# Will this change to a Trainium2 kernel pass its check?

The kernel runs 3 model parts in a row (bitnet, griffin, tinyllama) on the 8 cores of one Trainium2 chip. It is written with Tile and Bass and kept as a source tree under src/, which a build step joins into one file. The check builds it, runs it in the instruction-level simulator with the race detector on, and compares the outputs with a reference. The source before the change passes.

## The change

~~~diff
--- a/src/common/exchange.py
+++ b/src/common/exchange.py
@@ -28,6 +28,14 @@
         return sent
     def gather(self, every, mine, after=None):
         return self.send(every, mine, "R p f -> S p R f", after)
+    def scatter(self, every, mine, after=None):
+        sem = self.free.pop(0)
+        inc = self.cc.remote_dma_broadcast_einops(every, mine, remote_sem=sem, rearrange="R p S f -> S p R f")
+        if after is not None:
+            wait_for(self.tc, self.cc.last_trigger, after, "the landing bytes are free")
+        sent = self.cc.last_trigger
+        self.cc.wait_inc(sem, inc, acquire=[every])
+        return sent
     def stack(self, every, mine, after=None):
         return self.send(every, mine, "R p f -> S (R p) f", after)
 
--- a/src/griffin/down.py
+++ b/src/griffin/down.py
@@ -1,22 +1,29 @@
 from src.common.dims import ALU, CORES, P
 from src.common.matmul import Sum, Turns
-from src.griffin.config import FF_BLOCKS, T, TH, slot, tokens
-from src.griffin.up import hidden, landing
-def run(k, h, ready):
+from src.griffin.config import FF_BLOCKS, OWN_H, T, TH, slot, tokens
+from src.griffin.up import hidden
+def landing(k, h):
+    return k.ex.view("ex_a", OWN_H, h * CORES * OWN_H)
+def project(k, h):
     nc, ar = k.nc, k.ar
-    hid = landing(k, h)
-    ps = [ar.bank(f"g_down{h}", j, (P, TH), k.f32) for j in range(2)]
-    sums = [Sum(nc, p[:], CORES * FF_BLOCKS) for p in ps]
-    def part(i, j):
-        return [(ar.sb("g_wd")[:, FF_BLOCKS * r + i, j * P : j * P + P], hid[:, r, hidden(i)]) for r in range(CORES)]
-    for blocks in ((0, 1), (2, 3)):
-        for j in range(2):
-            for i in blocks:
-                sums[j].add(part(i, j))
-            if 3 in blocks:
-                y, x2 = ar.sb("g_y")[:, j * T : j * T + T][:, tokens(h)], ar.sb("g_x2")[:, slot(h)][:, j * TH : (j + 1) * TH]
-                nc.vector.tensor_tensor(y, ps[j][:], x2, ALU.add)
-                ready(k, j)
+    hid, mine = ar.sb(f"g_hid{h}"), ar.sb(f"g_part{h}")
+    for n in range(4):
+        ps = ar.bank(f"g_down{h}", n, (P, 4, TH), k.f32)
+        for i in range(4):
+            at = (4 * n + i) * P
+            Sum(nc, ps[:, i, :], FF_BLOCKS).add([(ar.sb("g_wd")[:, c, at : at + P], hid[:, hidden(c)]) for c in range(FF_BLOCKS)])
+        (nc.scalar.copy if n % 2 else nc.vector.tensor_copy)(mine[:, 2 * n : 2 * n + 2, :], ps[:].rearrange("p (s j) t -> p s (j t)", j=2))
+    k.marks[f"y1_{h}"] = k.ex.scatter(landing(k, h), mine[:])
+def collect(k, h, ready):
+    nc, ar = k.nc, k.ar
+    got = landing(k, h)
+    for j in range(2):
+        at = slice(j * TH, (j + 1) * TH)
+        ps = ar.bank("g_sum", 2 * h + j, (P, TH), k.f32)
+        Sum(nc, ps[:], CORES).add([(ar.sb("ident")[:], got[:, r, at]) for r in range(CORES)])
+        y = ar.sb("g_y")[:, j * T : j * T + T][:, tokens(h)]
+        nc.vector.tensor_tensor(y, ps[:], ar.sb("g_x2")[:, slot(h)][:, at], ALU.add)
+        ready(k, j)
 def rows(k, h):
     ar = k.ar
     ps = Turns(k.nc, ar, "g_rows").bank((P, 2 * P))
--- a/src/griffin/plan.py
+++ b/src/griffin/plan.py
@@ -1,7 +1,7 @@
 from src.common.arena import Item
 from src.common.dims import BF, CORES, F32, P
 from src.common.stages import B_DOWN, B_UP, G_DOWN, G_GATE, G_OUT, G_PROJ, G_UP, T_OUT
-from src.griffin.config import CHUNKS, FF_BLOCKS, FF_OWN, OWN, T, TAPS, TH
+from src.griffin.config import CHUNKS, D, FF_BLOCKS, FF_OWN, OWN, OWN_H, T, TAPS, TH
 ITEMS = [
     Item("g_wu", (P, CHUNKS, 256), BF, B_UP, G_PROJ),
     Item("g_wy", (P, CHUNKS, 256), BF, B_UP, G_PROJ),
@@ -10,7 +10,7 @@
     Item("g_wo", (P, CHUNKS, 256), BF, B_UP, G_OUT),
     Item("g_wg", (P, CHUNKS, FF_OWN), BF, B_DOWN, G_UP),
     Item("g_wm", (P, CHUNKS, FF_OWN), BF, B_DOWN, G_UP),
-    Item("g_wd", (P, CORES * FF_BLOCKS, 256), BF, B_DOWN, G_DOWN),
+    Item("g_wd", (P, FF_BLOCKS, D), BF, B_DOWN, G_DOWN),
     Item("g_col", (P, 32), F32, B_DOWN, G_DOWN),
     Item("g_xg", (P, OWN), BF, B_DOWN, G_PROJ),
     Item("g_sq", (P, OWN), BF, B_DOWN, G_OUT),
@@ -29,6 +29,8 @@
     Item("g_mix", (P, OWN), BF, G_GATE, G_OUT),
     Item("g_x2", (P, OWN), F32, G_OUT, G_DOWN),
     Item("g_x2g", (P, OWN), BF, G_OUT, G_UP),
+    Item("g_part0", (P, CORES, OWN_H), BF, G_UP, G_DOWN),
+    Item("g_part1", (P, CORES, OWN_H), BF, G_UP, G_DOWN),
     Item("g_hid0", (P, FF_BLOCKS * TH), BF, G_UP, G_DOWN),
     Item("g_hid1", (P, FF_BLOCKS * TH), BF, G_UP, G_DOWN),
     Item("g_y", (P, OWN), BF, G_DOWN, T_OUT),
@@ -37,6 +39,6 @@
 BANKS = {
     "g_stat": (5,), "g_conv": (5, 1), "g_proj0": (0, 1, 2, 3), "g_proj1": (4, 6, 7, 0),
     "g_gates0": (0, 1, 6, 7), "g_gates1": (2, 3, 4, 0), "g_out0": (1, 6), "g_out1": (2, 3),
-    "g_up0": (0, 1, 2, 3), "g_up1": (4, 6, 7, 0), "g_down0": (1, 2), "g_down1": (3, 5), "g_rows": (4,),
+    "g_up0": (0, 1, 2, 3), "g_up1": (4, 6, 7, 0), "g_down0": (1, 2), "g_down1": (3, 5), "g_sum": (0, 4, 6, 7), "g_rows": (4,),
 }
 
--- a/src/griffin/up.py
+++ b/src/griffin/up.py
@@ -4,8 +4,6 @@
 from src.griffin.proj import landed, sums
 def hidden(j):
     return slice(j * TH, (j + 1) * TH)
-def landing(k, h):
-    return k.ex.view("ex_a", FF_BLOCKS * TH) if h else k.ex.view("ex_b", FF_BLOCKS * TH, 4096)
 def run(k, h):
     ar, held = k.ar, []
     acts = landed(k.ex.view("ex_b", OWN), h)
@@ -25,7 +23,4 @@
         act = op("act", lambda e: e.activation(t[0][:], t[0][:], ACT.Gelu_apprx_tanh), gate)
         op("dve", lambda e: e.tensor_tensor(hid[:, hidden(j)], t[0][:], t[1][:], ALU.mult), up, act)
     k.chain.run([*t, rstd, hid, *ps], body)
-    if j % 2:
-        at = slice(hidden(j - 1).start, hidden(j).stop)
-        k.marks["hidb"] = k.ex.gather(landing(k, h)[:, :, at], hid[:, at])
 
--- a/src/main.py
+++ b/src/main.py
@@ -19,7 +19,8 @@
 def input_shard_spec():
     return {
         **{f"bitnet_w_{w}": (None, EIGHT) for w in ("k", "v", "gate", "up")},
-        **{f"griffin_{w}": (None, EIGHT) for w in ("taps", "w_y", "w_u", "w_r", "w_i", "w_o", "w_mgate", "w_mup", "w_mdown")},
+        **{f"griffin_{w}": (None, EIGHT) for w in ("taps", "w_y", "w_u", "w_r", "w_i", "w_o", "w_mgate", "w_mup")},
+        "griffin_w_mdown": (EIGHT, None),
         **{f"griffin_{v}": (EIGHT,) for v in ("g_a", "b_y", "b_u", "rate", "b_r", "b_i", "b_o", "g_m")},
         "tinyllama_g_a": (EIGHT,),
         "tinyllama_w_o": (None, EIGHT),
--- a/src/schedule.py
+++ b/src/schedule.py
@@ -73,7 +73,7 @@
     tables_of_all(k)
     down.run(k, enter.ready)
     k.nc.scalar.preload_act_table(ACT.Gelu_apprx_tanh)
-    consts.warm(k.nc, k.ar, "warm0", 12)
+    consts.warm(k.nc, k.ar, "warm0", 8)
 def griffin(k):
     for h in range(2):
         proj.run(k, h)
@@ -83,20 +83,20 @@
         gates.run(k, h)
     k.stream.run("g_wm", "g_wd", after="g_0")
     for h in range(2):
-        cache.turn_keys(k, range(4 * h, 4 * h + 4))
         if h == 0:
             consts.warm(k.nc, k.ar, "warm0", 10)
         g_out.run(k, h)
-    cache.turn_keys(k, range(8, 12))
+    cache.turn_keys(k)
     k.stream.run("t_wk1", "t_wv", "t_wq", "t_v", after="x2b_0")
     down.rows(k)
     down.send(k)
     for h in range(2):
         g_up.run(k, h)
+        g_down.project(k, h)
     t_load.double_keys(k)
-    g_down.run(k, 0, lambda k, j: None)
+    g_down.collect(k, 0, lambda k, j: None)
     g_down.rows(k, 0)
-    g_down.run(k, 1, t_enter.ready)
+    g_down.collect(k, 1, t_enter.ready)
     k.stream.run("t_wo", after="y1")
     k.sinks[0].store(k.outs[0])
     k.nc.scalar.preload_act_table(ACT.Exp)
~~~

## Review

The diff adds scatter to src/common/exchange.py and sends partial sums with after left at None. This look, taken from that hunk, asks how send, view and the free semaphore list work, and what after guards.

~~~text
$ cat -n src/common/exchange.py | sed -n '1,60p'
1	from src.common.arena import Item
2	from src.common.dims import BF, CORES, F32, GROUPS, P
3	from src.common.order import wait_for
4	from src.common.stages import LAST, LOAD
5	SENDS = 40
6	BUFFERS = {"ex_a": (P, 9216, BF), "ex_b": (P, 9216, BF), "ex_t": (48, 2560, BF), "ex_p0": (CORES, 320, F32), "ex_p1": (CORES, 512, F32)}
7	ITEMS = [Item(n, (p, c), t, LOAD, LAST) for n, (p, c, t) in BUFFERS.items()]
8	class Exchange:
9	    def __init__(self, tc, stack, arena):
10	        self.tc, self.scope, self.ar = tc, stack, arena
11	        self.bufs = [arena.sb(n)[:] for n in BUFFERS]
12	    def claim(self, buf):
13	        self.bufs.append(buf)
14	    def open(self):
15	        self.cc = self.scope.enter_context(self.tc.collective(replica_groups=GROUPS, shared_outs=self.bufs, sems=SENDS))
16	        self.free = list(self.cc.sems)
17	    def view(self, name, width, at=0, rows=None):
18	        buf = self.ar.sb(name)
19	        n = buf.shape[0] if rows is None else rows
20	        return buf[:n, at : at + CORES * width].rearrange("p (r f) -> p r f", r=CORES)
21	    def send(self, every, mine, pattern, after=None):
22	        sem = self.free.pop(0)
23	        inc = self.cc.remote_dma_broadcast_einops(every, mine, remote_sem=sem, repeat=pattern)
24	        if after is not None:
25	            wait_for(self.tc, self.cc.last_trigger, after, "the landing bytes are free")
26	        sent = self.cc.last_trigger
27	        self.cc.wait_inc(sem, inc, acquire=[every])
28	        return sent
29	    def gather(self, every, mine, after=None):
30	        return self.send(every, mine, "R p f -> S p R f", after)
31	    def stack(self, every, mine, after=None):
32	        return self.send(every, mine, "R p f -> S (R p) f", after)
~~~

The lines of src/common/exchange.py show that each send takes one semaphore of its own, that ex_a is 9216 columns wide, and that after is the explicit wait for free landing bytes. Scatter is called without it. This look asks which sends and views use ex_a, ex_b and their marks across src/.

~~~text
$ grep -rnE 'ex_a|ex_b|ex\.(gather|stack|send|view|claim)|marks|OWN_H|landing\(' src
src/griffin/gates.py:12:    sums(k, f"g_gates{h}", blocks, landed(k.ex.view("ex_b", OWN, 4096), h), leave)
src/griffin/gates.py:37:        k.marks[f"g_{h}"] = k.ex.gather(k.ex.view("ex_a", OWN)[:, :, slot(h)], mine)
src/griffin/down.py:7:    hid = landing(k, h)
src/griffin/proj.py:16:    every = k.ex.view("ex_b", OWN)
src/griffin/proj.py:57:    k.marks[f"u_{h}"] = k.ex.gather(k.ex.view("ex_b", OWN, 4096)[:, :, slot(h)], mine)
src/griffin/config.py:5:OWN_H = 2 * TH
src/griffin/config.py:14:    return slice(h * OWN_H, (h + 1) * OWN_H)
src/griffin/enter.py:14:    k.ex.stack(ar.sb("ex_p1")[:, at], part)
src/griffin/enter.py:15:    k.marks["y0"] = k.ex.gather(k.ex.view("ex_b", OWN)[:, :, at], ar.sb("g_xg")[:, at])
src/griffin/up.py:7:def landing(k, h):
src/griffin/up.py:8:    return k.ex.view("ex_a", FF_BLOCKS * TH) if h else k.ex.view("ex_b", FF_BLOCKS * TH, 4096)
src/griffin/up.py:11:    acts = landed(k.ex.view("ex_b", OWN), h)
src/griffin/up.py:30:        k.marks["hidb"] = k.ex.gather(landing(k, h)[:, :, at], hid[:, at])
src/griffin/out.py:16:            k.marks[f"x2b_{h}"] = k.ex.gather(k.ex.view("ex_b", OWN)[:, :, slot(h)], mine)
src/griffin/out.py:19:    sums(k, f"g_out{h}", blocks, landed(k.ex.view("ex_a", OWN), h), leave)
src/griffin/out.py:22:    k.ex.stack(ar.sb("ex_p0")[:, tokens(h)], part)
src/common/rank0.py:15:        k.ex.claim(self.rows[:, :])
src/common/rank0.py:33:                wait_for(k.tc, copy, k.marks[after], "the exchange goes first")
src/common/kit.py:22:        self.marks = {}
src/common/stream.py:33:            wait_for(tc, section, self.k.marks[after], "the exchange goes first")
src/common/exchange.py:6:BUFFERS = {"ex_a": (P, 9216, BF), "ex_b": (P, 9216, BF), "ex_t": (48, 2560, BF), "ex_p0": (CORES, 320, F32), "ex_p1": (CORES, 512, F32)}
src/tinyllama/enter.py:12:        k.marks["y1"] = k.ex.gather(k.ex.view("ex_b", 2 * B), ar.sb("t_xg")[:].rearrange("p j b -> p (j b)"))
src/tinyllama/enter.py:15:        k.ex.stack(ar.sb("ex_p1")[:, :B], ar.sb("t_part")[:])
src/tinyllama/enter.py:19:    every = k.ex.view("ex_b", 2 * B).rearrange("p r (j b) -> p (r j) b", j=2)
src/tinyllama/out.py:7:    k.ex.gather(k.ex.view("ex_b", 4 * NB, MIX_AT), k.ar.sb("t_mixT")[:].rearrange("p m b -> p (m b)"))
src/tinyllama/out.py:10:    mix = k.ex.view("ex_b", 4 * NB, MIX_AT)
src/tinyllama/out.py:18:    k.ex.gather(k.ex.view("ex_b", 2 * B, OUT_AT), y[:].rearrange("p j b -> p (j b)"))
src/tinyllama/out.py:21:    got = k.ex.view("ex_b", 2 * B, OUT_AT)
src/bitnet/down.py:8:    hid, tail = k.ex.view("ex_a", FF_BLOCKS * T), k.ex.view("ex_t", T, rows=FF_TAIL)
src/bitnet/up.py:27:    acts = moving(k.ex.view("ex_b", OWN))
src/bitnet/up.py:28:    landing = k.ex.view("ex_a", FF_BLOCKS * T)
src/bitnet/up.py:48:    k.ex.gather(k.ex.view("ex_t", T, rows=FF_TAIL), ar.sb("b_hidt")[:])
src/bitnet/up.py:52:    k.marks[f"hid_{j}"] = k.ex.gather(landing[:, :, j * T : (j + 1) * T], hid)
src/bitnet/attend.py:73:            k.marks["mix"] = k.ex.gather(k.ex.view("ex_a", OWN)[:, :, PARTS[j]], k.ar.sb("b_mix")[:, PARTS[j]])
src/bitnet/qkv.py:13:    k.marks["kv"] = k.ex.gather(k.ex.view("ex_b", 6 * KV_OWN), own[:].rearrange("p b n -> p (b n)"))
src/bitnet/qkv.py:16:    got = k.ex.view("ex_b", 6 * KV_OWN).rearrange("p r (b s n) -> p b r s n", b=3, s=2)
src/bitnet/out.py:11:    every = k.ex.view("ex_a", OWN)
src/bitnet/out.py:13:    landing = k.ex.view("ex_b", OWN)
src/bitnet/out.py:18:        k.marks[f"x2_{j}"] = k.ex.gather(landing[:, :, PARTS[j]], x2g[j])
src/bitnet/out.py:31:    k.ex.stack(ar.sb("ex_p0")[:, :T], ar.sb("b_part")[:])
~~~

The grep shows ex_a at offset 0 holding the g_0 and g_1 landings of gates.py:37, read at src/griffin/out.py:19, and scatter of half 0 now lands at offset 0 of ex_a where ex_b at 4096 was used. The hazards are remote readers of half 1 of ex_a when scatter 0 lands, banks, arena bytes and late streams. What does out.py wait on and send?

~~~text
$ cat -n src/griffin/out.py | sed -n '1,40p'
1	from src.bitnet.blocks import parts
2	from src.common import norms
3	from src.common.dims import ACT, ALU
4	from src.griffin.config import D, EPS, OWN, TH, slot, tokens
5	from src.griffin.proj import landed, sums
6	def run(k, h):
7	    nc, ar = k.nc, k.ar
8	    y, mine = parts(ar.sb("b_y")), ar.sb("g_x2g")[:, slot(h)]
9	    sq = [ar.sb("g_sq")[:, slot(h)][:, j * TH : (j + 1) * TH] for j in range(2)]
10	    def leave(j, ps):
11	        at = slice(j * TH, (j + 1) * TH)
12	        x2 = ar.sb("g_x2")[:, slot(h)][:, at]
13	        nc.vector.scalar_tensor_tensor(x2, ps[:], k.cols.col("g_b_o", j), y[j][:, tokens(h)], ALU.add, ALU.add)
14	        nc.vector.tensor_scalar(mine[:, at], x2, k.cols.col("g_g_m", j), None, ALU.mult)
15	        if j == 1:
16	            k.marks[f"x2b_{h}"] = k.ex.gather(k.ex.view("ex_b", OWN)[:, :, slot(h)], mine)
17	        nc.scalar.activation(sq[j], x2, ACT.Square)
18	    blocks = [(ar.sb("g_wo"), j) for j in range(2)]
19	    sums(k, f"g_out{h}", blocks, landed(k.ex.view("ex_a", OWN), h), leave)
20	    part = ar.sb("g_part")[:, tokens(h)]
21	    norms.partial_sums(nc, ar, part, sq, "g_stat")
22	    k.ex.stack(ar.sb("ex_p0")[:, tokens(h)], part)
23	def rstd_sum(k, h):
24	    at = 18 + h
25	    norms.rstd_sum(k.nc, k.ar, [k.ar.sb("ex_p0")[:, tokens(h)]], k.ar.sb("g_col")[:, at : at + 1], TH, D, EPS, "g_stat")
26	def rstd_spread(k, h):
27	    at = 18 + h
28	    norms.rstd_spread(k.nc, k.ar, k.ar.sb(f"g_rstd{h}"), k.ar.sb("g_col")[:, at : at + 1], TH, "g_stat")
~~~

The same grep left open how src/griffin/up.py orders its reads and what it needs from other cores before g_hid0 exists, which decides when scatter 0 can start. This look asks which landings and statistics the body of up.run consumes, per half.

~~~text
$ cat -n src/griffin/up.py | sed -n '1,31p'
1	from src.common.dims import ACT, ALU
2	from src.griffin.config import FF_BLOCKS, OWN, TH
3	from src.griffin.out import rstd_spread, rstd_sum
4	from src.griffin.proj import landed, sums
5	def hidden(j):
6	    return slice(j * TH, (j + 1) * TH)
7	def landing(k, h):
8	    return k.ex.view("ex_a", FF_BLOCKS * TH) if h else k.ex.view("ex_b", FF_BLOCKS * TH, 4096)
9	def run(k, h):
10	    ar, held = k.ar, []
11	    acts = landed(k.ex.view("ex_b", OWN), h)
12	    for j in range(FF_BLOCKS):
13	        sums(k, f"g_up{h}", [(ar.sb(w), j) for w in ("g_wg", "g_wm")], acts, lambda i, ps: held.append(ps), 2 * j)
14	        if j == 0:
15	            rstd_sum(k, h)
16	            continue
17	        if j == 1:
18	            rstd_spread(k, h)
19	            pair(k, h, 0, held[:2])
20	        pair(k, h, j, held[-2:])
21	def pair(k, h, j, ps):
22	    t, rstd, hid = [k.ar.next("g_tmp") for _ in range(2)], k.ar.sb(f"g_rstd{h}"), k.ar.sb(f"g_hid{h}")
23	    def body(op):
24	        gate, up = (op("dve", lambda e, i=i: e.tensor_tensor(t[i][:], ps[i][:], rstd[:], ALU.mult)) for i in range(2))
25	        act = op("act", lambda e: e.activation(t[0][:], t[0][:], ACT.Gelu_apprx_tanh), gate)
26	        op("dve", lambda e: e.tensor_tensor(hid[:, hidden(j)], t[0][:], t[1][:], ALU.mult), up, act)
27	    k.chain.run([*t, rstd, hid, *ps], body)
28	    if j % 2:
29	        at = slice(hidden(j - 1).start, hidden(j).stop)
30	        k.marks["hidb"] = k.ex.gather(landing(k, h)[:, :, at], hid[:, at])
~~~

out.py:16 sends x2b_h and line 22 stacks statistics after the ex_a reads of half h; up.py:11-18 takes only half h of each. Thus data alone ties scatter 0 to half 0, while line 19 of out.py for half 1 on another core may still read. Does wait_inc order the trigger?

~~~text
$ grep -rnE 'def (wait_inc|remote_dma_broadcast|remote_dma_broadcast_einops|collective|wait_for|_wait)|last_trigger|class .*Collective|shared_outs' lib/concourse
(library or docs, not printed)
~~~

The grep in lib/ pointed to lib/concourse/tile.py, class TileCollectiveContext at 603, with wait_inc at 727 and remote_dma_broadcast_einops at 952. This look asks what the class documentation says orders a send after earlier waits.

~~~text
$ cat -n lib/concourse/tile.py | sed -n '608,687p'
(library or docs, not printed)
~~~

This look asks where a plain wait_inc stands against a later send of the same collective, from line 727.

~~~text
$ cat -n lib/concourse/tile.py | sed -n '727,804p'
(library or docs, not printed)
~~~

The wait_inc text shows that, on one of the collective's own semaphores (not a kept one) and without block_collective, the marker executes nothing itself; this core's later accesses of the buffers in acquire still wait for the arrivals. Scatter 0 does not touch ex_b, where x2b_1 lands. What remains is instruction order before scatter 0. From the schedule hunk: what stands between g_out of half 1 and project of half 0?

~~~text
$ cat -n src/schedule.py | sed -n '66,125p'
66	    later_columns(k)
67	    up.pack_tails(k)
68	    consts.warm(k.nc, k.ar, "warm4", 6)
69	    up.run(k)
70	    k.stream.run("g_wu", "g_wy", after="hid_1")
71	    k.stream.run("g_wr", "g_wi", "g_wo", after="hid_2")
72	    k.cols.turn("rows", "g_stat")
73	    tables_of_all(k)
74	    down.run(k, enter.ready)
75	    k.nc.scalar.preload_act_table(ACT.Gelu_apprx_tanh)
76	    consts.warm(k.nc, k.ar, "warm0", 12)
77	def griffin(k):
78	    for h in range(2):
79	        proj.run(k, h)
80	    k.nc.scalar.preload_act_table(ACT.Exp)
81	    k.stream.run("t_k", "g_wg", after="u_1")
82	    for h in range(2):
83	        gates.run(k, h)
84	    k.stream.run("g_wm", "g_wd", after="g_0")
85	    for h in range(2):
86	        cache.turn_keys(k, range(4 * h, 4 * h + 4))
87	        if h == 0:
88	            consts.warm(k.nc, k.ar, "warm0", 10)
89	        g_out.run(k, h)
90	    cache.turn_keys(k, range(8, 12))
91	    k.stream.run("t_wk1", "t_wv", "t_wq", "t_v", after="x2b_0")
92	    down.rows(k)
93	    down.send(k)
94	    for h in range(2):
95	        g_up.run(k, h)
96	    t_load.double_keys(k)
97	    g_down.run(k, 0, lambda k, j: None)
98	    g_down.rows(k, 0)
99	    g_down.run(k, 1, t_enter.ready)
100	    k.stream.run("t_wo", after="y1")
101	    k.sinks[0].store(k.outs[0])
102	    k.nc.scalar.preload_act_table(ACT.Exp)
103	def tinyllama(k):
104	    consts.warm(k.nc, k.ar, "warm7", 10)
105	    t_enter.mine(k)
106	    g_down.rows(k, 1)
107	    g_down.send(k)
108	    t_enter.rstd(k)
109	    t_qkv.queries(k)
110	    t_qkv.keys(k)
111	    t_qkv.values(k)
112	    k.sinks[1].store(k.outs[1])
113	    t_attend.run(k)
114	    t_out.send_mix(k)
115	    consts.warm(k.nc, k.ar, "warm7", 8)
116	    t_out.project(k)
117	    t_out.finish(k)
118	def run(k):
119	    with k.tc.manual_schedule():
120	        bitnet(k)
121	        griffin(k)
122	        tinyllama(k)
~~~

The wait_inc result left open whether Tile keeps the traced order on one engine, since a matmul of up half 1 ahead of project half 0 would wait for x2b_1 from every core. This look asks how src/ sets the scheduler, and who names hidb.

~~~text
$ grep -rnE 'hidb|def (wait_for|bank|next|turn_keys|sums|landed|run|send|rows)\b|TileContext|[Ss]chedul|priority|in_order|reorder|^(T|TH|OWN|D|FF_[A-Z]+|CHUNKS) *=|after=' src
src/main.py:14:from src.schedule import run
src/griffin/gates.py:4:def run(k, h):
src/griffin/down.py:5:def run(k, h, ready):
src/griffin/down.py:20:def rows(k, h):
src/griffin/down.py:26:def send(k):
src/griffin/proj.py:5:def landed(every, h):
src/griffin/proj.py:9:def sums(k, banks, blocks, acts, leave, first=0):
src/griffin/proj.py:14:def run(k, h):
src/griffin/config.py:3:CHUNKS = D // 128
src/griffin/config.py:4:OWN = 2 * T
src/griffin/config.py:9:FF_OWN = 512
src/griffin/config.py:10:FF_BLOCKS = FF_OWN // 128
src/griffin/up.py:9:def run(k, h):
src/griffin/up.py:30:        k.marks["hidb"] = k.ex.gather(landing(k, h)[:, :, at], hid[:, at])
src/griffin/out.py:6:def run(k, h):
src/schedule.py:49:    k.stream.run("b_wox", "b_wgu0", "b_wgu1", after="kv")
src/schedule.py:62:    k.stream.run("b_wgu2", after="mix")
src/schedule.py:65:    k.stream.run("b_wd", "b_wdt", "b_wdx", "b_wdtx", after="x2_1")
src/schedule.py:70:    k.stream.run("g_wu", "g_wy", after="hid_1")
src/schedule.py:71:    k.stream.run("g_wr", "g_wi", "g_wo", after="hid_2")
src/schedule.py:81:    k.stream.run("t_k", "g_wg", after="u_1")
src/schedule.py:84:    k.stream.run("g_wm", "g_wd", after="g_0")
src/schedule.py:91:    k.stream.run("t_wk1", "t_wv", "t_wq", "t_v", after="x2b_0")
src/schedule.py:100:    k.stream.run("t_wo", after="y1")
src/schedule.py:118:def run(k):
src/schedule.py:119:    with k.tc.manual_schedule():
src/common/rank0.py:16:    def send(self, pieces):
src/common/rank0.py:26:    def store(self, out, after=None):
src/common/arena.py:49:    def next(self, name):
src/common/arena.py:54:    def bank(self, name, i, shape, dtype):
src/common/stream.py:17:    def run(self, *items, after=None, queue="big"):
src/common/order.py:4:def wait_for(tc, later, earlier, reason):
src/common/matmul.py:16:    def bank(self, shape):
src/common/exchange.py:21:    def send(self, every, mine, pattern, after=None):
src/common/exchange.py:29:    def gather(self, every, mine, after=None):
src/common/exchange.py:31:    def stack(self, every, mine, after=None):
src/common/pipeline.py:6:    def run(self, steps, ps, work, leave, by_act, tiles):
src/common/pipeline.py:32:    def run(self, tiles, body):
src/tinyllama/config.py:2:CHUNKS = D // 128
src/tinyllama/cache.py:4:def turn_keys(k, pairs=range(PAIRS)):
(53 lines in all)
~~~

schedule.py:119 opens manual_schedule and no line of src/ named hidb as after, so the mark is not missed. The traced order puts project 0 after up 0 and before up 1. This look asks in which slices landed and sums read ex_a and ex_b, since a wider read would wait for half 1 too.

~~~text
$ cat -n src/griffin/proj.py | sed -n '1,30p'
1	from src.common.dims import ACT, ALU, P
2	from src.common.matmul import Sum
3	from src.griffin.config import CHUNKS, OWN, T, TAPS, TH, slot, tokens
4	from src.griffin.enter import rstd_spread, rstd_sum
5	def landed(every, h):
6	    return [every[:, c // 2, slot(h)][:, (c % 2) * TH : (c % 2 + 1) * TH] for c in range(CHUNKS)]
7	def block(w, j, acts):
8	    return [(w[:, c, j * P : j * P + P], a) for c, a in enumerate(acts)]
9	def sums(k, banks, blocks, acts, leave, first=0):
10	    for i, (w, j) in enumerate(blocks):
11	        ps = k.ar.bank(banks, first + i, (P, TH), k.f32)
12	        Sum(k.nc, ps[:], len(acts)).add(block(w, j, acts))
13	        leave(i, ps)
14	def run(k, h):
15	    ar = k.ar
16	    every = k.ex.view("ex_b", OWN)
17	    acts = [every[:, c // 2, (c % 2) * T + h * TH : (c % 2) * T + h * TH + TH] for c in range(CHUNKS)]
18	    order = list(range(0, CHUNKS, 2)) + list(range(1, CHUNKS, 2))
19	    ps = [ar.bank(f"g_proj{h}", i, (P, TH), k.f32) for i in range(4)]
20	    all_sums = [Sum(k.nc, p[:], CHUNKS) for p in ps]
21	    ws = [(ar.sb(w), j) for w in ("g_wu", "g_wy") for j in range(2)]
22	    for i, (w, j) in enumerate(ws):
23	        all_sums[i].add([(w[:, c, j * P : j * P + P], acts[c]) for c in order[:8]])
24	    if h == 0:
25	        rstd_sum(k)
26	    for i, (w, j) in enumerate(ws):
27	        all_sums[i].add([(w[:, c, j * P : j * P + P], acts[c]) for c in order[8:]])
28	        if i == 1:
29	            if h == 0:
30	                rstd_spread(k)
~~~

What the halves cover depends on T, TH and OWN, and on slot and tokens. This look, from the slot calls in out.py and gates.py:37, asks for those definitions and OWN_H, to compare the columns of half 1 in ex_a with those of scatter 0.

~~~text
$ grep -rnE . src/griffin/config.py
1:T, D = 256, 2048
2:HALVES, TH = 2, 128
3:CHUNKS = D // 128
4:OWN = 2 * T
5:OWN_H = 2 * TH
6:EPS = 1e-6
7:TAPS = 4
8:RATE = 8.0
9:FF_OWN = 512
10:FF_BLOCKS = FF_OWN // 128
11:def tokens(h):
12:    return slice(h * TH, (h + 1) * TH)
13:def slot(h):
14:    return slice(h * OWN_H, (h + 1) * OWN_H)
~~~

down.rows and down.send stand between g_out half 1 and up half 0 in schedule.py:92-93, and k.ex.claim in rank0.py:15 shows a shared buffer there. This look asks whether send or its neighbours wait for half 1 of other cores before scatter 0.

~~~text
$ cat -n src/common/rank0.py | sed -n '1,45p'
1	from concourse import mybir
2	from concourse.libnrt import PhysicalAddress, fabric_of
3	from src.common.dims import BF, CORES
4	from src.common.order import wait_for
5	NODE = 128
6	FABRIC = fabric_of("TRN2")
7	def _places():
8	    return {pa.to_logical(): pa for pa in map(PhysicalAddress.from_phys, range(NODE))}
9	def _mask(a, b):
10	    return FABRIC.reachable_engines(a.rid, a.se_id, b.rid, b.se_id)
11	class RowSink:
12	    def __init__(self, k, name, shape):
13	        self.k, self.places, self.sent = k, _places(), 0
14	        self.rows = k.nc.dram_tensor(name, list(shape), BF)
15	        k.ex.claim(self.rows[:, :])
16	    def send(self, pieces):
17	        self.sem = self.k.ex.free.pop(0)
18	        tc, cc = self.k.tc, self.k.ex.cc
19	        for arm in tc.SwitchCoreId([mybir.EngineType.Pool], n=NODE):
20	            rank = arm.logical % CORES
21	            to = self.places[arm.logical - rank]
22	            todo = pieces(rank, self.rows)
23	            for out, in_ in todo:
24	                cc.remote_dma(out, in_, remote_sem=self.sem, pid=to.pnc, routing_id=to.rid, dma_engine_mask=_mask(arm.pa, to))
25	        self.sent = len(todo)
26	    def store(self, out, after=None):
27	        k, to = self.k, self.places[0]
28	        total = self.sent * sum(_mask(self.places[r], to).bit_count() for r in range(CORES))
29	        with k.tc.If(k.core(k.nc.sync).id < 1):
30	            k.ex.cc.wait_inc(self.sem, total, acquire=[self.rows[:, :]])
31	            copy = k.nc.sync.dma_start(out=out[:, :], in_=self.rows[:, :])
32	            if after is not None:
33	                wait_for(k.tc, copy, k.marks[after], "the exchange goes first")
~~~

proj.py:6 reads half h alone; config.py gives TH 128, OWN 512, OWN_H 256; rank0.py:16-25 shows sends and no wait_for in send. Scatter 0 covers ex_a columns 0 to 2047, and half 1 of ranks 0 to 3 lies there, for instance at 256 to 511. Mark hidb is closed: it is not named as after. Arena room, the order of the g_wd shards and the bank overlap of g_sum are open. Does the check report the race?

## Verdict

1. The change sends partial sums of half 0 into ex_a at 0. Before, half 0 of the hidden values landed in ex_b at 4096 (up.py:8), and ex_a was used only for half 1 of them.
2. gates.py:37 fills ex_a with rank stride 512. out.py:19 reads slot(1), columns 256 to 511 of each rank. Scatter 0 covers 8 x 256 = 2048 columns, so it overwrites half 1 of ranks 0 to 3 on every core.
3. A sender needs x2b_0 and the half 0 statistics from the others (up.py:11-18, out.py:16 and 22). A core sends both before it runs g_out for half 1 (schedule.py:85-89), so they do not say that its reads of half 1 are over.
4. x2b_1 would say it, but manual_schedule (schedule.py:119) keeps project 0 ahead of up 1, its reader. The sends at schedule.py:92-93 likely wait for nothing remote; the part of RowSink.send that was read has no wait.
5. The wait_inc marker of x2b_1 is on one of the collective's own semaphores and lacks block_collective, so it executes nothing itself, and scatter 0 touches no buffer that it acquires; announcing x2b_1 does not hold scatter 0. Its after is None. Local order covers the sender's own reads, not those of a peer.
6. Scatter 1 follows up 1, thus x2b_1 from all cores, and is closed. Mark hidb is closed.
7. Arena room, g_wd shard order, and the banks of g_sum stay open; they weigh less than the missing remote order. Outcome: a peer's scatter 0 races with the matmuls of g_out half 1.

Forecast: data race.

## The check

~~~text
tile_stack_bitnet_griffin_tinyllama.py: 45 modules, 1673 lines
E   concourse.bass_interp.WorkerRaceCondition: Worker process crashed during simulation: 1 (exit code 1), 2 (exit code 1), 3 (exit code 1), 4 (exit code 1), 5 (exit code 1), 6 (exit code 1), 7 (exit code 1), 8 (exit code 1)
E   Worker 1 raised bass_rust.RaceCondition: Multi-core race on ex_a_1_100: prior op issued by core 0, current op issued by core 7 (detected on core 0)
E   WRITE(ex_a_1_100) without proper synchronization with prior op READ(ex_a_1_100) which is core 0 PE instruction #1873, but this WRITE is only synchronized with core 0 PE instructions through #1827.
E   Prior Instruction I-1949 :  PE Matmult out=[dt.float32@bank3_243_1942_set:[[128, 128], [1, 128]]] in=[dt.bfloat16@ex_a_1_100_set+1792:[[9216, 128], [1, 128]], dt.bfloat16@g_wo_171_1235_set+1664:[[4096, 128], [1, 128]]] start_tensor_calc=False stop_tensor_calc=False tile_size=(128, 128) tile_position=(0, 0) ldweights=False  layer=timed_kernel
E   Current Instruction I-3078 :  PL RemoteDMABroadcastHostgenTriggerAnt wait:S[Activation_88]>=83 out=[dt.bfloat16@ex_a_1_100_set:[[9216, 128], [1, 2048]]] in=[dt.bfloat16@g_part0_288_3005_set:[[2048, 128], [1, 2048]]] contiguous_bytes=512 remote_sem=147 remote_sem_name=collective_25_88 local_sem_update=SyncUpdate(sync_type='semaphore', id=174, ant_name='DMAHOSTGEN2_88', update_mode='sem-add-imm', update_value=16, update_reg=None) src_stride_d=512 src_stride_i=262144 src_stride_j=0 dst_stride_s=512 dst_stride_i=262144 dst_stride_j=0 dim_i=128 dim_j=1 dst_shared=False cce=0 cce_dtype=0 replica_group_size=8 port_peer_only=False  layer=timed_kernel
E   Prior READ AP: PhysicalAccessPattern(ap=[[9216, 128], [1, 128]], offset=1792, dtype=dt.bfloat16, dynamic_ap_info=None, memref='ex_a_1_100', memsetref='ex_a_1_100_set', shape_register=None, bass_ap=None)
E   Current WRITE AP: PhysicalAccessPattern(ap=[[9216, 128], [1, 256]], offset=1792, dtype=dt.bfloat16, dynamic_ap_info=None, memref='ex_a_1_100', memsetref='ex_a_1_100_set', shape_register=None, bass_ap=None)
E   Shadow view of prior READ:1494
E   Shadow view of current WRITE:1421
E   Prior Instruction Traceback:
E     File "test_sim_stack_bitnet_griffin_tinyllama.py", line 1161, in test_tile_stack_bitnet_griffin_tinyllama
E       _rtest()
E     File "test_sim_stack_bitnet_griffin_tinyllama.py", line 867, in test_tile_stack_bitnet_griffin_tinyllama
E       _ret = tile_stack_bitnet_griffin_tinyllama_kernel(tc, ins, outs)
E     File "src/main.py:34, in tile_stack_bitnet_griffin_tinyllama_kernel
E       schedule__run(common_kit__Kit(tc, stack, ins, outs, arena, {**bitnet_load__LOADS, **griffin_load__LOADS, **tinyllama_load__LOADS}))
E     File "src/schedule.py:121, in schedule__run
E       schedule__griffin(k)
E     File "src/schedule.py:88, in schedule__griffin
E       griffin_out__run(k, h)
E     File "src/griffin/out.py:19, in griffin_out__run
E       griffin_proj__sums(k, f"g_out{h}", blocks, griffin_proj__landed(k.ex.view("ex_a", griffin_config__OWN), h), leave)
E     File "src/griffin/proj.py:12, in griffin_proj__sums
E       common_matmul__Sum(k.nc, ps[:], len(acts)).add(griffin_proj__block(w, j, acts))
E     File "src/common/matmul.py:7, in add
E       self.nc.tensor.matmul(self.out, lhsT, rhs, start=self.done == 0, stop=self.done == self.n - 1)
E   Current Instruction Traceback:
E     File "test_sim_stack_bitnet_griffin_tinyllama.py", line 1161, in test_tile_stack_bitnet_griffin_tinyllama
E       _rtest()
E     File "test_sim_stack_bitnet_griffin_tinyllama.py", line 867, in test_tile_stack_bitnet_griffin_tinyllama
E       _ret = tile_stack_bitnet_griffin_tinyllama_kernel(tc, ins, outs)
E     File "src/main.py:34, in tile_stack_bitnet_griffin_tinyllama_kernel
E       schedule__run(common_kit__Kit(tc, stack, ins, outs, arena, {**bitnet_load__LOADS, **griffin_load__LOADS, **tinyllama_load__LOADS}))
E     File "src/schedule.py:121, in schedule__run
E       schedule__griffin(k)
E     File "src/schedule.py:95, in schedule__griffin
E       griffin_down__project(k, h)
E     File "src/griffin/down.py:16, in griffin_down__project
E       k.marks[f"y1_{h}"] = k.ex.scatter(griffin_down__landing(k, h), mine[:])
E     File "src/common/exchange.py:33, in scatter
...
E       trigger = self.tc.nc.gpsimd.remote_dma_broadcast_einops(
E     File "concourse/bass.py", line 830, in remote_dma_broadcast_einops
E   (The other workers' errors are in this exception's `raised`, and on stderr.)
1 failed
~~~

## Finding the cause

The check names a race on ex_a: the matmul of g_out half 1 on core 0 at column 1792 against scatter 0 from core 7. Columns 4096 to 8191 of ex_a are a candidate place. Their earlier user is bitnet; this look asks how bitnet down reads ex_a before its y0 sends.

~~~text
$ grep -rnE . src/bitnet/down.py
1:from src.bitnet.blocks import halved, parts, three_blocks
2:from src.bitnet.config import FF_BLOCKS, FF_TAIL, HALF_T, T
3:from src.common.dims import ALU, CORES, P, blocks
4:from src.common.matmul import Sum, Turns
5:def run(k, ready):
6:    nc, ar = k.nc, k.ar
7:    x2, y = parts(ar.sb("b_x2")), parts(ar.sb("b_y"))
8:    hid, tail = k.ex.view("ex_a", FF_BLOCKS * T), k.ex.view("ex_t", T, rows=FF_TAIL)
9:    ps = [ar.bank("b_down", j, (P, T if j < 2 else HALF_T), k.f32) for j in range(3)]
10:    h, ht = ar.sb("b_hidh"), ar.sb("b_hidth")
11:    for i in range(FF_BLOCKS):
12:        halved(k, h[:, i], hid[:, :, i * T : (i + 1) * T])
13:    halved(k, ht[:], tail)
14:    def pairs(j):
15:        if j == 2:
16:            body = [[(ar.sb("b_wdx")[:, r, i, :], h[:, i, r, :]) for r in range(CORES)] for i in range(FF_BLOCKS)]
17:            return body + [[(ar.sb("b_wdtx")[:, r, :], ht[:, r, :]) for r in range(CORES)]]
18:        cols = slice(j * P, j * P + P)
19:        body = [[(ar.sb("b_wd")[:, r, i, cols], hid[:, r, i * T : (i + 1) * T]) for r in range(CORES)] for i in range(FF_BLOCKS)]
20:        return body + [[(ar.sb("b_wdt")[:, r, cols], tail[:, r, :]) for r in range(CORES)]]
21:    def leave(j):
22:        nc.vector.tensor_tensor(y[j], ps[j][:], x2[j], ALU.add)
23:        ready(k, j)
24:    three_blocks([Sum(nc, p[:], CORES * (FF_BLOCKS + 1)) for p in ps], pairs, leave)
25:def rows(k):
26:    nc, ar = k.nc, k.ar
27:    turns = Turns(nc, ar, "b_rows")
28:    y = parts(ar.sb("b_y"))
29:    for b, (a, m) in enumerate(blocks(T)):
30:        ps = turns.bank((P, 2 * P))
31:        for j in range(2):
32:            turns.turn(ps[:m, j * P : j * P + P], y[j][:, a : a + m])
33:        turns.leave(ar.sb("b_yrow")[:m, b, :], ps[:m])
34:    ps = turns.bank((P, 2 * P))
35:    for b in range(2):
36:        turns.turn(ps[:80, b * P : b * P + P], y[2][:, 80 * b : 80 * b + 80])
37:    turns.leave(ar.sb("b_yrowx")[:].rearrange("p b n -> p (b n)"), ps[:80])
38:def send(k):
39:    ar = k.ar
40:    def pieces(rank, rows):
(48 lines in all)
~~~

The race message leaves open whether a core sends y0, named in the first grep at enter.py:15, after all its bitnet reads of ex_a. This look asks in which order enter.py sends y0, which decides whether ex_a above column 4096 is free on every core.

~~~text
$ cat -n src/griffin/enter.py | sed -n '1,30p'
1	from src.bitnet.blocks import parts
2	from src.common import norms
3	from src.common.dims import ACT, ALU
4	from src.griffin.config import D, EPS, OWN, T
5	def ready(k, j):
6	    nc, ar = k.nc, k.ar
7	    if j == 2:
8	        return
9	    y, at = parts(ar.sb("b_y"))[j][:, :T], slice(j * T, j * T + T)
10	    nc.scalar.activation(ar.sb("g_sq")[:, at], y, ACT.Square)
11	    nc.vector.tensor_scalar(ar.sb("g_xg")[:, at], y, k.cols.col("g_g_a", j), None, ALU.mult)
12	    part = ar.sb("g_part")[:, at]
13	    norms.partial_sums(nc, ar, part, [ar.sb("g_sq")[:, at]], "g_stat")
14	    k.ex.stack(ar.sb("ex_p1")[:, at], part)
15	    k.marks["y0"] = k.ex.gather(k.ex.view("ex_b", OWN)[:, :, at], ar.sb("g_xg")[:, at])
16	def rstd_sum(k):
17	    norms.rstd_sum(k.nc, k.ar, [k.ar.sb("ex_p1")[:, j * T : j * T + T] for j in range(2)], k.ar.sb("g_col")[:, 16:18], T, D, EPS, "g_stat")
18	def rstd_spread(k):
19	    norms.rstd_spread(k.nc, k.ar, k.ar.sb("g_rstd"), k.ar.sb("g_col")[:, 16:18], T, "g_stat")
~~~

The race ended the run before values were compared, and the order of the g_wd rows stayed open in the trace. This look asks how g_wd is loaded from griffin_w_mdown, to see whether the load fits the new shape of FF_BLOCKS by D and the row shard.

~~~text
$ grep -rnE 'g_wd|w_mdown|def (rows_of|chunks|load|source|weight|view)' src
src/main.py:23:        "griffin_w_mdown": (EIGHT, None),
src/griffin/down.py:14:            Sum(nc, ps[:, i, :], FF_BLOCKS).add([(ar.sb("g_wd")[:, c, at : at + P], hid[:, hidden(c)]) for c in range(FF_BLOCKS)])
src/griffin/plan.py:13:    Item("g_wd", (P, FF_BLOCKS, D), BF, B_DOWN, G_DOWN),
src/griffin/load.py:5:def weight(name):
src/schedule.py:84:    k.stream.run("g_wm", "g_wd", after="g_0")
src/common/consts.py:43:    def load(self, rows, engine):
src/common/exchange.py:17:    def view(self, name, width, at=0, rows=None):
src/tinyllama/load.py:3:def weight(name):
src/build.py:158:def load(name):
src/bitnet/up.py:15:def weight(k, c, at):
src/bitnet/load.py:4:def chunks(w, cols):
~~~

bitnet down reads ex_a through hid and the copies of lines 11-12, consumed by PE sums; enter.py:15 sends y0 from the ready call. The grep for g_wd showed weight at src/griffin/load.py:5. This look asks how that load orders the weight rows of w_mdown.

~~~text
$ cat -n src/griffin/load.py | sed -n '1,45p'
1	from src.common.dims import P
2	from src.griffin.config import TAPS
3	COLUMNS = ("g_a", "b_y", "b_u", "rate", "b_r", "b_i", "b_o", "g_m")
4	WEIGHTS = {"wu": "u", "wy": "y", "wr": "r", "wi": "i", "wo": "o", "wg": "mgate", "wm": "mup", "wd": "mdown"}
5	def weight(name):
6	    return lambda k, t: [(t[:], k.ins[name].rearrange("(k p) n -> p k n", p=P))]
7	LOADS = {f"g_{item}": weight(f"griffin_w_{name}") for item, name in WEIGHTS.items()}
8	def columns(k):
9	    for name in COLUMNS:
10	        k.cols.add("g_" + name, k.ins["griffin_" + name].rearrange("(j p) -> j p", p=P))
11	    k.cols.add("g_taps", k.ins["griffin_taps"].rearrange("t (j p) -> (t j) p", p=P))
12	    assert TAPS == 4
~~~

load.py:6 splits the 512 row shard into four chunks of 128 partitions, which fits g_wd and the hidden blocks of down.py:14. The race cause is thus the landing place. The question is whether moving both halves above column 4096 of ex_a ends the race and whether the outputs then match.

The detector names a read of ex_a at column 1792 by PE instruction 1873 of core 0 (src/griffin/out.py:19, g_out of half 1) against the write of scatter 0 from core 7 (src/griffin/down.py:16), which is ordered only behind PE instruction 1827 of core 0. Column 1792 is rank 3, slot(1), in the layout with stride OWN = 512. Up 0 of the sender takes x2b_0 and the half 0 statistics, and core 0 sends these without waiting for its g_out of half 1; nothing that the sender takes before scatter 0 says that those reads are over. The changed landing in down.py puts half 0 at ex_a 0 to 2047, over those columns, where the old one used ex_b from 4096. The g landings fill 8 x 512 = 4096 columns, so two scatters of 8 x 256 = 2048 fit at 4096 to 8191, within 9216.

~~~diff
--- a/src/griffin/down.py
+++ b/src/griffin/down.py
@@ -1,9 +1,9 @@
 from src.common.dims import ALU, CORES, P
 from src.common.matmul import Sum, Turns
-from src.griffin.config import FF_BLOCKS, OWN_H, T, TH, slot, tokens
+from src.griffin.config import FF_BLOCKS, OWN, OWN_H, T, TH, slot, tokens
 from src.griffin.up import hidden
 def landing(k, h):
-    return k.ex.view("ex_a", OWN_H, h * CORES * OWN_H)
+    return k.ex.view("ex_a", OWN_H, CORES * (OWN + h * OWN_H))
 def project(k, h):
     nc, ar = k.nc, k.ar
     hid, mine = ar.sb(f"g_hid{h}"), ar.sb(f"g_part{h}")
~~~

The race on ex_a should disappear, since both scatters land on columns that g_out does not read and whose bitnet reads precede the u exchange of each core. The check likely passes; a wrong value from the rearrange of scatter would be the likeliest remaining fault.

~~~text
tile_stack_bitnet_griffin_tinyllama.py: 45 modules, 1673 lines
Relative error of output 0 in the simulator: 5.188e-03
Relative error of output 1 in the simulator: 6.729e-03
Relative error of output 2 in the simulator: 6.807e-03
1 passed
~~~

The fix was run again with one part left out at a time (lines of the changed kernel):
- src/griffin/down.py:3: needed; without it: E   NameError: name 'OWN' is not defined
- src/griffin/down.py:6: needed; without it: E   concourse.bass_interp.WorkerRaceCondition: Worker process crashed during simulation: 1 (exit code 1), 2 (exit code 1), 3 (exit code 1), 4 (exit code 1), 5 (exit code 1), 6 (exit code 1), 7 (exit c

## Why

The changed landing in src/griffin/down.py puts scatter 0 at columns 0 to 2047 of ex_a, where src/griffin/out.py:19 reads slot(1) of ranks 0 to 3 for g_out of half 1. Up of half 0 on the sender takes x2b_0 and the half 0 statistics, which a peer sends before those reads. The failed run reports a RaceCondition on ex_a: a read at column 1792 by PE instruction 1873 of core 0, against a write from core 7 synchronized only through 1827. With both scatters at columns 4096 to 8191 the check passed; with that line left out it ended in a WorkerRaceCondition again.

In these versions, sending the half 0 hidden values or partial sums held where each peer's earlier reads of the landing columns came before its x2b_0, and failed where such reads came after it.

Read before the verdict: src/common/exchange.py:1-60, src/griffin/out.py:1-40, src/griffin/up.py:1-31, lib/concourse/tile.py:608-687, lib/concourse/tile.py:727-804, src/schedule.py:66-125, src/griffin/proj.py:1-30, src/common/rank0.py:1-45.
